# Will this change to a Trainium2 kernel pass its check?

The kernel runs 3 model parts in a row (eva02, sana, gemma270) on the 8 cores of one Trainium2 chip. It is written with Tile and Bass and kept as a source tree under src/, which a build step joins into one file. The check builds it, runs it in the instruction-level simulator with the race detector on, and compares the outputs with a reference. The source before the change passes.

## The change

~~~diff
--- a/src/eva02/qkv.py
+++ b/src/eva02/qkv.py
@@ -1,6 +1,5 @@
 from concourse import mybir
 ACT = mybir.ActivationFunctionType
-OP = mybir.AluOpType
 BANKS = {("q", 0): 6, ("k", 0): 7, ("q", 1): 2, ("k", 1): 3}
 def project(m, L, g, cols):
     w = {n: m.stream.use("e_qkv", i) for i, n in enumerate("qk")}
@@ -13,14 +12,9 @@
             marks[n] = m.nc.tensor.matmul(m.psum.bank(BANKS[n, g]), w[n][:, k, :], L.hT[:, k, g * 512 : (g + 1) * 512], start=k == 0, stop=k == 7)
     marks = {n: m.pe.mark(inst) for n, inst in marks.items()}
     for n in "kq":
-        lane = m.dve if (n, g) == ("q", 1) else m.act
-        lane.wait(marks[n], cols.ready)
-        dst, bank, bias = L.raw[n][:, g * 512 : (g + 1) * 512], BANKS[n, g], cols.col(f"eva02_b_{n}", 0)
-        if lane is m.act:
-            inst = m.nc.scalar.activation(dst, m.psum.bank(bank), ACT.Identity, bias=bias, scale=1.0)
-        else:
-            inst = m.nc.vector.tensor_scalar(dst, m.psum.bank(bank), bias, None, OP.add)
-        mark = lane.mark(inst)
+        m.act.wait(marks[n], cols.ready)
+        dst, bank = L.raw[n][:, g * 512 : (g + 1) * 512], BANKS[n, g]
+        mark = m.act.mark(m.nc.scalar.activation(dst, m.psum.bank(bank), ACT.Identity, bias=cols.col(f"eva02_b_{n}", 0), scale=1.0))
         m.bank_free(mark, bank)
         L.raw_at[n, g] = mark
 def project_v(m, L, tile):
~~~

## Review

The diff moves the ("q", 1) evacuation from the vector lane to the scalar lane in src/eva02/qkv.py. This look is to show the whole file: which names remain in use, whether OP is used elsewhere in it, and who reads L.raw and L.raw_at.

~~~text
$ cat -n src/eva02/qkv.py | sed -n '1,70p'
1	from concourse import mybir
2	ACT = mybir.ActivationFunctionType
3	OP = mybir.AluOpType
4	BANKS = {("q", 0): 6, ("k", 0): 7, ("q", 1): 2, ("k", 1): 3}
5	def project(m, L, g, cols):
6	    w = {n: m.stream.use("e_qkv", i) for i, n in enumerate("qk")}
7	    for n in "qk":
8	        m.bank_wait(BANKS[n, g])
9	    marks = {}
10	    for k in range(8):
11	        m.pe.wait(L.hT_at[g][k])
12	        for n in "kq":
13	            marks[n] = m.nc.tensor.matmul(m.psum.bank(BANKS[n, g]), w[n][:, k, :], L.hT[:, k, g * 512 : (g + 1) * 512], start=k == 0, stop=k == 7)
14	    marks = {n: m.pe.mark(inst) for n, inst in marks.items()}
15	    for n in "kq":
16	        lane = m.dve if (n, g) == ("q", 1) else m.act
17	        lane.wait(marks[n], cols.ready)
18	        dst, bank, bias = L.raw[n][:, g * 512 : (g + 1) * 512], BANKS[n, g], cols.col(f"eva02_b_{n}", 0)
19	        if lane is m.act:
20	            inst = m.nc.scalar.activation(dst, m.psum.bank(bank), ACT.Identity, bias=bias, scale=1.0)
21	        else:
22	            inst = m.nc.vector.tensor_scalar(dst, m.psum.bank(bank), bias, None, OP.add)
23	        mark = lane.mark(inst)
24	        m.bank_free(mark, bank)
25	        L.raw_at[n, g] = mark
26	def project_v(m, L, tile):
27	    bank, w = 6 + tile // 4, m.stream.use("e_qkv", 2)
28	    if tile % 4 == 0:
29	        m.bank_wait(bank)
30	    out = m.psum.bank(bank)[:, (tile % 4) * 128 : (tile % 4 + 1) * 128]
31	    for k in range(8):
32	        inst = m.nc.tensor.matmul(out, L.hT[:, k, tile * 128 : (tile + 1) * 128], w[:, k, :], start=k == 0, stop=k == 7)
33	    L.v_done = m.pe.mark(inst)
34	    if tile % 4 == 3:
35	        keep_v(m, L, tile // 4, bank)
36	def keep_v(m, L, g, bank):
37	    m.act.wait(L.v_done, L.va_ones)
38	    src = m.psum.bank(bank).rearrange("p (t h e) -> p t h e", t=4, h=2)
39	    for h in range(2):
40	        L.va_at = m.act.mark(m.nc.scalar.copy(L.va[:, g * 4 : g * 4 + 4, h, 0:64], src[:, :, h, :]))
41	    m.bank_free(L.va_at, bank)
~~~

Inside qkv.py, OP occurs on lines 3 and 22, both touched by the diff; L.raw_at is written at 25 and its readers are not there. This look asks how the source tree is laid out: which files exist in src/, so that the lane class can be found.

~~~text
$ wc -l src/*
    1 src/NAME
  206 src/build.py
   57 src/common/arena.py
  113 src/common/consts.py
   21 src/common/dense.py
   72 src/common/exchange.py
   77 src/common/machine.py
   26 src/common/norm.py
    3 src/common/order.py
   21 src/common/pair.py
   59 src/common/stream.py
   40 src/common/turn.py
    6 src/common/warm.py
   94 src/eva02/attend.py
   11 src/eva02/config.py
   47 src/eva02/ffn.py
   36 src/eva02/hidden.py
   60 src/eva02/layer.py
   42 src/eva02/norm_in.py
   38 src/eva02/peaks.py
   59 src/eva02/plan.py
   37 src/eva02/project.py
   41 src/eva02/qkv.py
   25 src/eva02/rope.py
   43 src/eva02/tokens.py
   75 src/gemma270/attend.py
   10 src/gemma270/cache.py
    8 src/gemma270/config.py
   83 src/gemma270/ffn.py
   17 src/gemma270/layer.py
   70 src/gemma270/plan.py
   29 src/gemma270/project.py
   60 src/gemma270/qkv.py
   29 src/gemma270/rms.py
   15 src/gemma270/tables.py
   12 src/main.py
   14 src/sana/config.py
   39 src/sana/ffn.py
   23 src/sana/layer.py
   36 src/sana/mix.py
   15 src/sana/norm_in.py
   46 src/sana/plan.py
   28 src/sana/project.py
   48 src/sana/qkv.py
   97 src/schedule.py
 1989 total
~~~

What do the lanes, marks, waits and bank_free in src/common/machine.py do?

~~~text
$ cat -n src/common/machine.py | sed -n '1,77p'
1	from contextlib import contextmanager
2	from concourse import mybir
3	from src.common import arena
4	class Lane:
5	    def __init__(self, tc, engine, name):
6	        self.e = engine
7	        self.sem = tc.alloc_semaphore(f"{name}_count")
8	        self.n, self.seen, self.section = 0, {}, None
9	    def enter(self, section):
10	        self.n, self.section = 0, section
11	        self.seen = {k: v for k, v in self.seen.items() if k[1] is None}
12	    def mark(self, inst):
13	        inst.then_inc(self.sem, 1)
14	        self.n += 1
15	        return (self.sem, self.n, self.section)
16	    @property
17	    def so_far(self):
18	        return (self.sem, self.n, self.section)
19	    def wait(self, *marks):
20	        for m in marks:
21	            if isinstance(m, list):
22	                self.wait(*m)
23	            elif m is not None and m[2] in (None, self.section):
24	                sem, value, section = m
25	                key = (id(sem), section)
26	                if self.seen.get(key, 0) < value:
27	                    self.e.wait_ge(sem, value)
28	                    self.seen[key] = value
29	class Batch:
30	    def __init__(self, tc, name):
31	        self.sem = tc.alloc_semaphore(name)
32	        self.n = 0
33	    def add(self, lane, out, in_):
34	        lane.e.dma_start(out=out, in_=in_).then_inc(self.sem, 16)
35	        self.n += 16
36	    @property
37	    def all(self):
38	        return (self.sem, self.n, None)
39	class Machine:
40	    def __init__(self, tc, ins):
41	        nc = tc.nc
42	        self.tc, self.nc, self.ins = tc, nc, ins
43	        self.pe = Lane(tc, nc.tensor, "pe")
44	        self.act = Lane(tc, nc.scalar, "act")
45	        self.dve = Lane(tc, nc.vector, "dve")
46	        self.pool = Lane(tc, nc.gpsimd, "pool")
47	        self.sp = Lane(tc, nc.sync, "sp")
48	        self.lanes = (self.pe, self.act, self.dve, self.pool, self.sp)
49	        self.sbuf = arena.Sbuf(nc)
50	        self.psum = arena.Psum(nc)
51	        self.const = {}
52	        self.stream = None
53	        self.exchange = None
54	    @contextmanager
55	    def section(self, name):
56	        done = {}
57	        for lane in self.lanes:
58	            lane.enter(name)
59	        self.psum.free = [None] * 8
60	        before = {i.name for i in self.nc.all_instructions()}
61	        with self.tc.tile_critical(name=name, done=done):
62	            self.also, self.named = {}, []
63	            yield self
64	            body = [i for i in self.nc.all_instructions() if i.name not in before]
65	            mine = [*self.sbuf.touched(body), self.psum.t[:], *self.named]
66	            for lane in self.lanes[:4]:
67	                if lane.n:
68	                    done[(lane.sem, lane.n)] = mine
69	            for (sem, value, _), tensors in self.also.items():
70	                done[(sem, value)] = tensors
71	    def preload(self, function):
72	        self.nc.scalar.preload_act_table(getattr(mybir.ActivationFunctionType, function))
73	    def bank_wait(self, bank):
74	        self.pe.wait(self.psum.free[bank])
75	    def bank_free(self, mark, *banks):
76	        for b in banks:
77	            self.psum.free[b] = mark
~~~

eva02's readers are still to be seen. This look asks for each place in src/eva02 that reads raw, raw_at, bank_wait or bank_free.

~~~text
$ grep -rnE 'raw|bank_|BANKS|qkv|\.count|v_done|va_ones' src/eva02
src/eva02/tokens.py:37:            m.bank_wait(bank)
src/eva02/tokens.py:43:            m.bank_free(L.trig_ready, bank)
src/eva02/norm_in.py:6:TURN_BANKS = ((0, 1, 2, 3), (4, 5, 0, 1))
src/eva02/norm_in.py:25:    for bank in TURN_BANKS[g]:
src/eva02/norm_in.py:26:        m.bank_wait(bank)
src/eva02/norm_in.py:31:        out = m.psum.half_words(TURN_BANKS[g][k // 2])[:, at : at + 128]
src/eva02/norm_in.py:42:        L.hT_at[g] += turn.out_scaled(m, lane, TURN_BANKS[g][i], pieces, L.turned[g, i])
src/eva02/layer.py:3:from src.eva02 import attend, ffn, hidden, norm_in, project, qkv, rope, tokens
src/eva02/layer.py:12:    L.va_ones = pool.mark(g.memset(L.va, 1.0))
src/eva02/layer.py:18:    L.scored, L.rounded, L.raw_at, L.products_at, L.turn_free, L.turns, L.arm_at, L.row_at, L.peak_at, L.mix_at = {}, {}, {}, {}, [None, None], 0, {}, {}, {}, {}
src/eva02/layer.py:31:    qkv.project(m, L, 0, cols)
src/eva02/layer.py:38:    qkv.project(m, L, 1, cols)
src/eva02/project.py:26:        m.bank_free(done, half)
src/eva02/rope.py:2:from src.eva02.qkv import BANKS
src/eva02/rope.py:5:    x = L.raw[n][:, g * 512 : (g + 1) * 512]
src/eva02/rope.py:7:    dve.wait(L.raw_at[n, g], L.trig_ready, L.turn_free[L.turns % 2])
src/eva02/rope.py:14:    bank, at, t = BANKS[n, g], slice(g * 512, (g + 1) * 512), m.nc.tensor
src/eva02/rope.py:17:    m.bank_wait(bank)
src/eva02/rope.py:24:    m.bank_free([a, b], bank)
src/eva02/plan.py:12:        self.raw = {"q": w.put("qb", [128, C.TOKENS], BF16), "k": w.put("kb", [128, C.TOKENS], BF16)}
src/eva02/plan.py:49:    out = [Load("e_qkv", [(i * 1024, [128, 8, 128], w[n].rearrange("(p k) n -> p k n", k=8)) for i, n in enumerate("qkv")])]
src/eva02/peaks.py:8:        m.bank_wait(pair + half)
src/eva02/peaks.py:17:        m.bank_free(mark, *((pair, pair + 1) if whole else (pair + half,)))
src/eva02/peaks.py:29:    m.bank_wait(bank)
src/eva02/peaks.py:37:    m.bank_free(mark, bank)
src/eva02/ffn.py:23:        m.bank_free(act, banks[0])
src/eva02/ffn.py:26:        m.bank_free(done, banks[1])
src/eva02/attend.py:2:from src.eva02 import peaks, qkv
src/eva02/attend.py:5:SUM_BANKS = {0: (4, 5), 1: (6, 7)}
src/eva02/attend.py:11:        m.bank_wait(pair + half)
src/eva02/attend.py:17:    m.bank_free(mark, pair, pair + 1)
src/eva02/attend.py:23:        bank = SUM_BANKS[h][q // 4]
src/eva02/attend.py:26:            m.bank_wait(bank)
src/eva02/attend.py:35:        bank = SUM_BANKS[h][half]
src/eva02/attend.py:41:        m.bank_free(L.mix_at[h, half], bank)
src/eva02/attend.py:46:        m.bank_wait(half)
src/eva02/attend.py:57:        m.bank_free(L.mixT_at[-1], half)
src/eva02/attend.py:63:        qkv.project_v(m, L, tile)
src/eva02/attend.py:64:    m.stream.done("e_qkv", L.v_done)
src/eva02/attend.py:65:    L.early_free = [L.v_done]
(52 lines in all)
~~~

The layer driver decides the engine order around the moved instruction. What does src/eva02/layer.py issue before and after the g = 1 projection?

~~~text
$ cat -n src/eva02/layer.py | sed -n '1,60p'
1	from src.common import pair, warm
2	from src.eva02 import config as C
3	from src.eva02 import attend, ffn, hidden, norm_in, project, qkv, rope, tokens
4	def fill(m, L):
5	    g, pool = m.nc.gpsimd, m.pool
6	    pool.wait(pool.so_far)
7	    for n, value in (("q", 0.0), ("k", -1.0)):
8	        for h in range(2):
9	            other = slice(64 - 64 * h, 128 - 64 * h)
10	            pool.wait(pool.mark(g.memset(L.arm[n][other, h, :], value)))
11	    L.arm_filled = pool.so_far
12	    L.va_ones = pool.mark(g.memset(L.va, 1.0))
13	def clear_old(m, L):
14	    for g in range(2):
15	        m.dve.mark(m.nc.vector.memset(L.zhT[0 : C.OLD, g, C.HID_KT - 1, :], 0.0))
16	def begin(m, L):
17	    L.rstd_at, L.z_at, L.turned, L.hT_at = {}, {}, {}, {0: [], 1: []}
18	    L.scored, L.rounded, L.raw_at, L.products_at, L.turn_free, L.turns, L.arm_at, L.row_at, L.peak_at, L.mix_at = {}, {}, {}, {}, [None, None], 0, {}, {}, {}, {}
19	    L.p_at, L.p_free = [None] * 3, [None] * 3
20	def projections(m, L, cols, strided):
21	    act, dve = m.act, m.dve
22	    norm_in.stats(m, L, range(0, 4))
23	    norm_in.join(m, L, 0)
24	    norm_in.stats(m, L, range(4, 5))
25	    norm_in.normalize(m, L, 0)
26	    norm_in.stats(m, L, range(5, 8))
27	    norm_in.join(m, L, 1)
28	    norm_in.transposes(m, L, 0)
29	    norm_in.leave(m, L, 0, strided, [act] * 4)
30	    norm_in.normalize(m, L, 1)
31	    qkv.project(m, L, 0, cols)
32	    norm_in.transposes(m, L, 1)
33	    for n in "kq":
34	        rope.products(m, L, n, 0)
35	    norm_in.leave(m, L, 1, strided, [act, dve, dve, act])
36	    for n in "kq":
37	        rope.combine(m, L, n, 0)
38	    qkv.project(m, L, 1, cols)
39	    for n in "kq":
40	        rope.products(m, L, n, 1)
41	    for n in "kq":
42	        rope.combine(m, L, n, 1)
43	def rest(m, L, cols, rows, with_half, meanwhile):
44	    clear_old(m, L)
45	    marks = project.project(m, L, rows)
46	    project.residual(m, L, marks, lambda: meanwhile(0))
47	    project.turn_own(m, L, cols)
48	    ffn.gate_up(m, L, rows)
49	    L.zh_at, L.zhT_at = {}, {}
50	    hidden.normalize(m, L, 1)
51	    meanwhile(1)
52	    warm.keep(m, 3, 3, L.half_at[1])
53	    hidden.turned(m, L, 1, cols, (4, 5, 6), (m.act, m.dve, m.act))
54	    hidden.normalize(m, L, 0)
55	    own_turned = lambda half: half == 0 and hidden.turned(m, L, 0, cols, (7, 4, 5), (m.act, m.dve, m.act))
56	    marks = ffn.down(m, L, rows, 1, 0, own_turned)
57	    part_at = pair.send_sums(m, "part", L.part_peer, L.part, C.SPANS, marks, 0)
58	    m.stream.hold("s_o0", part_at)
59	    marks = ffn.down(m, L, rows, 0, 2)
60	    L.y_at = pair.finish(m, L.x1, L.part_peer, part_at, L.y, C.SPANS, marks, 2, with_half)
~~~

Rope likely reads the raw tiles. On which engines does src/eva02/rope.py read them, and with which waits?

~~~text
$ cat -n src/eva02/rope.py | sed -n '1,25p'
1	from concourse import mybir
2	from src.eva02.qkv import BANKS
3	OP = mybir.AluOpType
4	def products(m, L, n, g):
5	    x = L.raw[n][:, g * 512 : (g + 1) * 512]
6	    v, dve = m.nc.vector, m.dve
7	    dve.wait(L.raw_at[n, g], L.trig_ready, L.turn_free[L.turns % 2])
8	    slot = L.turns % 2
9	    at = slice(g * 512, (g + 1) * 512)
10	    dve.mark(v.tensor_tensor(L.t1[:, slot, :], x, L.cosT[:, at], OP.mult))
11	    L.products_at[n, g] = (slot, dve.mark(v.tensor_tensor(L.t2[:, slot, :], x, L.sinT[:, at], OP.mult)))
12	    L.turns += 1
13	def combine(m, L, n, g):
14	    bank, at, t = BANKS[n, g], slice(g * 512, (g + 1) * 512), m.nc.tensor
15	    slot, done = L.products_at[n, g]
16	    m.pe.wait(done, m.const["eye_at"])
17	    m.bank_wait(bank)
18	    t.matmul(m.psum.bank(bank), m.const["eye"], L.t1[:, slot, :], start=True, stop=False)
19	    summed = L.turn_free[slot] = m.pe.mark(t.matmul(m.psum.bank(bank), m.const["swap"], L.t2[:, slot, :], start=False, stop=True))
20	    m.act.wait(summed, L.arm_filled)
21	    a = m.act.mark(m.nc.scalar.copy(L.arm[n][0:64, 0, at], m.psum.bank(bank)[0:64, :]))
22	    m.dve.wait(summed, L.arm_filled)
23	    b = m.dve.mark(m.nc.vector.tensor_copy(L.arm[n][64:128, 1, at], m.psum.bank(bank)[64:128, :]))
24	    m.bank_free([a, b], bank)
25	    L.arm_at[n, g] = [a, b]
~~~

Hazards named: a DVE read of raw q losing its wait; DVE reads of cols that leaned on the removed cols.ready wait; bank 2 reuse; ACT queue order; lane counts. How does src/common/consts.py set ready?

~~~text
$ cat -n src/common/consts.py | sed -n '56,113p'
56	    def row(self, name, a, b):
57	        part, col = self.at[name]
58	        self.m.pe.wait(self.loaded, self.m.const["hot_at"])
59	        return self.m.const["hot"][:, part // 32, :], self.t[:, col + a : col + b]
60	class Columns:
61	    def __init__(self, m, shelf, group, names):
62	        self.m, self.at, self.group = m, {}, group
63	        total = 0
64	        for name, n in names:
65	            self.at[name] = (total, n)
66	            total += n
67	        self.total = total
68	        self.raw = shelf.put(f"stage_{group}", [128, 128], BF16)
69	        self.t = shelf.put(f"cols_{group}", [128, total], FP32)
70	    def clear(self):
71	        self.zeroed = self.m.pool.mark(self.m.nc.gpsimd.memset(self.raw, 0.0))
72	    def load(self, lane):
73	        batch = Batch(self.m.tc, f"cols_{self.group}")
74	        lane.wait(self.zeroed)
75	        for name, (at, n) in self.at.items():
76	            source = self.m.ins[name]
77	            if len(source.shape) == 2:
78	                source = source[0, :]
79	            whole = source.shape[0] // 128
80	            batch.add(lane, self.raw[at : at + whole, :], source[0 : whole * 128].rearrange("(n p) -> n p", p=128))
81	            if whole < n:
82	                batch.add(lane, self.raw[at + whole : at + n, :], source[-128 + source.shape[0] :].unsqueeze(0))
83	        self.loaded = batch.all
84	    def turn(self, bank):
85	        m = self.m
86	        m.pe.wait(self.loaded, m.const["eye_at"])
87	        m.bank_wait(bank)
88	        out = m.psum.half_words(bank, self.total)
89	        done = m.pe.mark(m.nc.tensor.transpose(out, self.raw[0 : self.total, :], m.const["eye"][0 : self.total, 0 : self.total]))
90	        m.act.wait(done)
91	        self.ready = m.act.mark(m.nc.scalar.copy(self.t, out))
92	        m.bank_free(self.ready, bank)
93	    def col(self, name, i):
94	        at, n = self.at[name]
95	        assert i < n
96	        return self.t[:, at + i : at + i + 1]
97	class Strided:
98	    def __init__(self, m, shelf, gain, shift):
99	        self.m, self.names = m, (gain, shift)
100	        self.raw = shelf.put("strided_raw", [128, 2, 8], BF16)
101	        self.t = shelf.put("strided", [128, 2, 8], FP32)
102	    def load(self, lane):
103	        batch = Batch(self.m.tc, "strided")
104	        for i, name in enumerate(self.names):
105	            batch.add(lane, self.raw[:, i, :], self.m.ins[name].rearrange("(p k) -> p k", k=8))
106	        self.loaded = batch.all
107	    def widen(self):
108	        self.m.act.wait(self.loaded)
109	        self.strided_at = self.m.act.mark(self.m.nc.scalar.copy(self.t, self.raw))
110	    def gain(self, k):
111	        return self.t[:, 0, k : k + 1]
112	    def shift(self, k):
113	        return self.t[:, 1, k : k + 1]
~~~

The sections decide what Tile orders for the lanes. Where does src/schedule.py open the section with projections?

~~~text
$ cat -n src/schedule.py | sed -n '1,80p'
1	from src.common import consts, order
2	from src.common.arena import Shelf
3	from src.common.exchange import Exchange
4	from src.common.machine import Machine
5	from src.common.stream import Stream
6	from src.eva02 import attend, layer as eva02, project, tokens
7	from src.eva02.plan import Plan as EvaPlan, loads as eva_loads
8	from src.gemma270 import cache, layer as gemma, tables as gemma_tables
9	from src.gemma270.plan import Plan as GemmaPlan, cols as gemma_cols, load_cache, loads as gemma_loads
10	from src.sana import layer as sana, norm_in
11	from src.sana.plan import Plan as SanaPlan, loads as sana_loads
12	EVA_COLS = [("eva02_g_m", 8), ("eva02_b_m", 8), ("eva02_g_hid", 11), ("eva02_b_hid", 11), ("eva02_b_q", 1), ("eva02_b_k", 1), ("eva02_b_v", 1)]
13	SANA_COLS = [("sana_g_a", 9), ("sana_b_a", 9), ("sana_g_m", 9), ("sana_b_m", 9), ("sana_b_q", 9), ("sana_b_mup", 12)]
14	ROWS = [("eva02_b_gate", 0, 0), ("sana_b_o", 0, 1344), ("eva02_b_up", 32, 0), ("sana_b_mdown", 32, 1344)]
15	ROWS += [("sana_b_k", 64, 0), ("sana_b_v", 64, 1152), ("eva02_b_o", 96, 0), ("eva02_b_down", 96, 1024)]
16	def store(nc, out, sent, own, a=0, b=128):
17	    if b == 128:
18	        nc.sync.dma_start(out=order.blocks(out[:, :])[0], in_=own)
19	    target = out[:, :].rearrange("(p s) d -> p s d", s=8)
20	    source = sent.rearrange("(s p) d -> p s d", s=8)
21	    nc.sync.dma_start(out=target[a:b, 1:8], in_=source[a:b, 1:8], cond=nc.sync.partition_id() == 0)
22	def program(tc, ins, outs):
23	    nc = tc.nc
24	    y0_all = nc.dram_tensor("y0_all", [1024, 1024], outs[0].dtype)[:, :]
25	    y1_all = nc.dram_tensor("y1_all", [1024, 1152], outs[0].dtype)[:, :]
26	    m = Machine(tc, ins)
27	    m.stream, m.exchange = Stream(m), Exchange(m)
28	    m.stream.plan(eva_loads(ins) + sana_loads(ins) + gemma_loads(ins))
29	    E = EvaPlan(m)
30	    S = SanaPlan(m, E.y)
31	    G = GemmaPlan(m, S.y)
32	    shelf = Shelf(m.sbuf, "c", "const")
33	    consts.place(m, shelf)
34	    cols = consts.Columns(m, shelf, "e", EVA_COLS)
35	    scols = consts.Columns(m, shelf, "s", SANA_COLS)
36	    gcols = consts.Columns(m, shelf, "g", gemma_cols())
37	    rows = consts.Rows(m, shelf, 2496)
38	    strided = consts.Strided(m, shelf, "eva02_g_a", "eva02_b_a")
39	    with m.section("eva02"):
40	        consts.load(m, m.act)
41	        tokens.load_trig(m, E)
42	        tokens.load_all(m, E, "e_qkv")
43	        consts.build(m)
44	        for x in (cols, scols, gcols):
45	            x.clear()
46	        strided.load(m.act)
47	        cols.load(m.act)
48	        eva02.begin(m, E)
49	        eva02.fill(m, E)
50	        tokens.tables(m, E)
51	        strided.widen()
52	        cols.turn(3)
53	        eva02.projections(m, E, cols, strided)
54	        hello = m.exchange.hello(E.arm_at["q", 1])
55	        attend.run(m, E, cols, rows.clear)
56	        m.preload("Silu")
57	        m.stream.issue(upto=m.stream.loads[14].name)
58	        m.sp.wait(hello)
59	        load_cache(m, G, "k", E.early_free)
60	        tokens.load_own(m, E)
61	        rows.load(m.sp, ROWS)
62	        scols.load(m.sp)
63	        gcols.load(m.sp)
64	        project.trade(m, E)
65	        scols.turn(3)
66	        gcols.turn(4)
67	        turn_keys = lambda groups, banks, lane=m.act: [cache.turn_keys(m, G, n, bank, lane) for n, bank in zip(groups, banks)]
68	        beside_norm = lambda i: turn_keys(*(((0, 1, 2), (4, 5, 6)), ((3, 4, 5), (2, 3, 7)))[i])
69	        eva02.rest(m, E, cols, rows, lambda half, mark: norm_in.moments(m, S, half, mark), beside_norm)
70	        load_cache(m, G, "v", [E.recv_at])
71	        m.stream.issue(upto="s_up0")
72	    with m.section("sana"):
73	        m.preload("Gelu_apprx_tanh")
74	        there = []
75	        def beside_norm():
76	            there.append(m.exchange.to_first("y0", y0_all, E.y, E.y_at))
77	            turn_keys((6, 7), (6, 0))
78	        def beside_state():
79	            turn_keys((8, 9), (4, 5), m.dve)
80	            gemma_tables.build(m, G, gcols)
~~~

The attend step follows projections on the same lanes. Does src/eva02/attend.py read cols or reuse banks 2 and 3, and with which waits on the vector engine?

~~~text
$ cat -n src/eva02/attend.py | sed -n '1,80p'
1	from concourse import mybir
2	from src.eva02 import peaks, qkv
3	OP = mybir.AluOpType
4	ACT = mybir.ActivationFunctionType
5	SUM_BANKS = {0: (4, 5), 1: (6, 7)}
6	def scores(m, L, step):
7	    h, tile = divmod(step, 8)
8	    pair = 2 * (step % 2)
9	    for half in range(2):
10	        m.pe.wait(L.row_at[h, half])
11	        m.bank_wait(pair + half)
12	        lhs = L.arm["k"][:, h, tile * 128 : (tile + 1) * 128]
13	        inst = m.nc.tensor.matmul(m.psum.bank(pair + half), lhs, L.arm["q"][:, h, half * 512 : half * 512 + 512], start=True, stop=True)
14	    m.act.wait(m.pe.mark(inst), L.p_free[step % 3])
15	    src = m.psum.banks(pair, 2).rearrange("p a b -> p (a b)")
16	    mark = m.act.mark(m.nc.scalar.activation(L.p[:, step % 3, :], src, ACT.Exp, bias=m.const["zero"][:, 0:1], scale=0.125))
17	    m.bank_free(mark, pair, pair + 1)
18	    L.p_at[step % 3] = mark
19	def values(m, L, step):
20	    h, tile = divmod(step, 8)
21	    m.pe.wait(L.p_at[step % 3], L.va_at)
22	    for q in range(8):
23	        bank = SUM_BANKS[h][q // 4]
24	        first = tile == 0 and q % 4 == 0
25	        if first:
26	            m.bank_wait(bank)
27	        out = m.psum.bank(bank)[:, (q % 4) * 65 : (q % 4) * 65 + 65]
28	        lhs = L.p[:, step % 3, q * 128 : (q + 1) * 128]
29	        inst = m.nc.tensor.matmul(out, lhs, L.va[:, tile, h, 0:65], start=first, stop=tile == 7, skip_group_check=True)
30	    L.p_free[step % 3] = m.pe.mark(inst)
31	def divide(m, L, h):
32	    v, dve = m.nc.vector, m.dve
33	    dve.wait(L.p_free[(h * 8 + 7) % 3])
34	    for half in range(2):
35	        bank = SUM_BANKS[h][half]
36	        src = m.psum.bank(bank, 260).rearrange("p (q e) -> p q e", e=65)
37	        over = L.over[:, h, half * 4 : half * 4 + 4]
38	        dve.wait(dve.mark(v.reciprocal(over, src[:, :, 64])))
39	        dst = L.mix[:, half * 4 : half * 4 + 4, h * 64 : h * 64 + 64]
40	        L.mix_at[h, half] = dve.mark(v.tensor_tensor(dst, src[:, :, 0:64], over.unsqueeze(2).to_broadcast([128, 4, 64]), OP.mult))
41	        m.bank_free(L.mix_at[h, half], bank)
42	def turn_mix(m, L, cols):
43	    L.mixT_at = []
44	    for half, lane in ((0, m.act), (1, m.dve)):
45	        m.pe.wait(L.mix_at[0, half], L.mix_at[1, half])
46	        m.bank_wait(half)
47	        ps = m.psum.half_words(half, 512)
48	        for i in range(4):
49	            inst = m.nc.tensor.transpose(ps[:, i * 128 : (i + 1) * 128], L.mix[:, half * 4 + i, :], m.const["eye"])
50	        lane.wait(m.pe.mark(inst))
51	        dst, bias = L.mixT[:, half * 512 : half * 512 + 512], cols.col("eva02_b_v", 0)
52	        if lane is m.act:
53	            inst = m.nc.scalar.activation(dst, ps, ACT.Identity, bias=bias, scale=1.0)
54	        else:
55	            inst = m.nc.vector.tensor_scalar(dst, ps, bias, None, OP.add)
56	        L.mixT_at.append(lane.mark(inst))
57	        m.bank_free(L.mixT_at[-1], half)
58	def run(m, L, cols, after_rows):
59	    for tile in range(8):
60	        peaks.find(m, L, 0, tile, 2 * (tile % 3))
61	        if tile == 4:
62	            peaks.round_peaks(m, L, 0, 0)
63	        qkv.project_v(m, L, tile)
64	    m.stream.done("e_qkv", L.v_done)
65	    L.early_free = [L.v_done]
66	    peaks.move_peaks(m, L, 0, 0, 6)
67	    peaks.score(m, L, 1, 0, 4)
68	    peaks.round_peaks(m, L, 0, 1)
69	    peaks.move_peaks(m, L, 0, 1, 7)
70	    peaks.reduce(m, L, 1, 0, 4, False)
71	    after_rows()
72	    scores(m, L, 0)
73	    scores(m, L, 1)
74	    peaks.find(m, L, 1, 1, 6, False)
75	    for step in range(16):
76	        values(m, L, step)
77	        if step < 6:
78	            scores(m, L, step + 2)
79	            peaks.find(m, L, 1, step + 2, 6, False)
80	            if step == 2:
~~~

turn_mix lets the vector lane read eva02_b_v at attend.py 51 to 55 with no wait on cols.ready, so it leans on earlier waits; rope.py 7 gives one through raw_at. The scalar lane gains one increment in the eva02 section and the vector lane loses one. Is there a literal count in src/ that waits on a lane semaphore apart from Lane.wait?

~~~text
$ grep -rnE 'wait_ge|\.n\b|so_far|then_inc|\.seen' src
src/common/stream.py:56:                lane.e.dma_start(out=self.view(load, part), in_=source).then_inc(self.sems[load.slot], 16)
src/common/machine.py:8:        self.n, self.seen, self.section = 0, {}, None
src/common/machine.py:10:        self.n, self.section = 0, section
src/common/machine.py:11:        self.seen = {k: v for k, v in self.seen.items() if k[1] is None}
src/common/machine.py:13:        inst.then_inc(self.sem, 1)
src/common/machine.py:14:        self.n += 1
src/common/machine.py:15:        return (self.sem, self.n, self.section)
src/common/machine.py:17:    def so_far(self):
src/common/machine.py:18:        return (self.sem, self.n, self.section)
src/common/machine.py:26:                if self.seen.get(key, 0) < value:
src/common/machine.py:27:                    self.e.wait_ge(sem, value)
src/common/machine.py:28:                    self.seen[key] = value
src/common/machine.py:32:        self.n = 0
src/common/machine.py:34:        lane.e.dma_start(out=out, in_=in_).then_inc(self.sem, 16)
src/common/machine.py:35:        self.n += 16
src/common/machine.py:38:        return (self.sem, self.n, None)
src/common/machine.py:67:                if lane.n:
src/common/machine.py:68:                    done[(lane.sem, lane.n)] = mine
src/common/exchange.py:64:        s.wait_ge(there, (s.partition_id() == 0) * total)
src/eva02/layer.py:6:    pool.wait(pool.so_far)
src/eva02/layer.py:11:    L.arm_filled = pool.so_far
~~~

The grep found no literal lane count: of its two wait_ge calls, machine.py 27 takes semaphore and value from a mark, and exchange.py 64 waits on there. The k evacuation on qkv.py 20 already uses Identity. What does the check return for the changed kernel?

## Verdict

1. The change moves the q, g = 1 evacuation (bank 2 into raw q) from the vector to the scalar lane. OP leaves qkv.py, where line 22 was its one use.
2. Raw q read: rope.py 7 waits on raw_at, now a scalar mark; both steps lie in one section, so machine.py 23 keeps it.
3. Bank 2: qkv.py 24 stores that mark, and rope.py 17 makes the tensor engine wait before overwriting.
4. Weightiest: attend.py 51 to 55 lets the vector lane read cols without waiting on cols.ready. The ready mark (consts.py 91) comes from the scalar lane before projections (schedule.py 52, 53). The vector wait on raw_at in rope.py 7 has a higher count on that semaphore, so it covers the read. Closed.
5. Queue: the scalar lane waits for the k mark, then for the q mark of the same matmul loop (qkv.py 10 to 14); that loop's inputs precede both. No cycle.
6. Counts: Lane.mark computes them and the grep found no literal lane count. Identity with bias already serves q and k for g = 0.

Forecast: passes.

## The check

~~~text
tile_stack_eva02_sana_gemma270.py: 43 modules, 1821 lines
Relative error of output 0 in the simulator: 4.702e-03
Relative error of output 1 in the simulator: 4.269e-03
Relative error of output 2 in the simulator: 5.582e-03
1 passed
~~~

## What the pass rests on

The check passed, as forecast. The safety rests on the vector wait for raw_at of q, group 1 in rope.py 7, since writer and reader now lie on two engines. Where in the library is RaceCondition described, and what must overlap for it?

~~~text
$ grep -rnE 'RaceCondition|race_detect|SemaphoreRace|vector clock|uninitialized' lib/concourse
(library or docs, not printed)
~~~

The library grep runs beside this one. Do the docs say whether the race detector judges by missing order alone, or by accesses that overlap in time, and which report comes first when a read is early?

~~~text
$ grep -rnE '[Rr]ace detector|RaceCondition|happens-before|vector clock' docs
(library or docs, not printed)
~~~

How do the changed evacuation and the waits on raw_at now read in src/eva02?

~~~text
$ grep -rnE 'raw_at|m\.act\.wait\(marks' src/eva02
src/eva02/layer.py:18:    L.scored, L.rounded, L.raw_at, L.products_at, L.turn_free, L.turns, L.arm_at, L.row_at, L.peak_at, L.mix_at = {}, {}, {}, {}, [None, None], 0, {}, {}, {}, {}
src/eva02/rope.py:7:    dve.wait(L.raw_at[n, g], L.trig_ready, L.turn_free[L.turns % 2])
src/eva02/ffn.py:21:        m.act.wait(marks["gate"], silu_free[n % 2])
src/eva02/qkv.py:15:        m.act.wait(marks[n], cols.ready)
src/eva02/qkv.py:19:        L.raw_at[n, g] = mark
~~~

The library lists RaceCondition in race_detector.pyi lines 41 to 54, and the docs grep gave no page on which of a missing order and an early read is reported first. rope.py 7 holds the one wait on raw_at in src/eva02. What does the check report when just the q, group 1 wait there is gone?

The wait in rope.py line 7 on raw_at for q, group 1 holds the vector engine back until the scalar engine has written raw q columns 512 to 1023 at qkv.py line 17. Before the change that writer was the vector engine itself. Without the wait, the vector engine keeps the k, group 1 mark, set before the q activation, and the slot 1 mark of combine for q, group 0, which comes earlier still. Neither orders the q write before the two products that read it, so the race detector should report an unordered write and read of e_qb.

~~~diff
--- a/src/eva02/rope.py
+++ b/src/eva02/rope.py
@@ -4,7 +4,7 @@
 def products(m, L, n, g):
     x = L.raw[n][:, g * 512 : (g + 1) * 512]
     v, dve = m.nc.vector, m.dve
-    dve.wait(L.raw_at[n, g], L.trig_ready, L.turn_free[L.turns % 2])
+    dve.wait(None if (n, g) == ("q", 1) else L.raw_at[n, g], L.trig_ready, L.turn_free[L.turns % 2])
     slot = L.turns % 2
     at = slice(g * 512, (g + 1) * 512)
     dve.mark(v.tensor_tensor(L.t1[:, slot, :], x, L.cosT[:, at], OP.mult))
~~~

The build succeeds, and the run ends with RaceCondition between the scalar activation that writes e_qb for group 1 (qkv.py 17) and a vector product that reads it (rope.py 10 or 11). No deadlock.

~~~text
tile_stack_eva02_sana_gemma270.py: 43 modules, 1821 lines
E   concourse.bass_interp.WorkerRaceCondition: Worker process crashed during simulation: 1 (exit code 1), 2 (exit code 1), 3 (exit code 1), 4 (exit code 1), 5 (exit code 1), 6 (exit code 1), 7 (exit code 1), 8 (exit code 1)
E   Worker 1 raised bass_rust.RaceCondition: Single-core race (core 0)
E   READ(timed_kernel/e_qb_99) without proper synchronization with prior op WRITE(timed_kernel/e_qb_99) which is Activation instruction #42, but this READ is only synchronized with Activation instructions through #41.
E   Prior Instruction I-534 : ACT Activation wait:S[pe_count]>=19 out=[dt.bfloat16@timed_kernel/e_qb_99_set+512:[[1024, 128], [1, 512]]] in=[dt.float32@banks_set+1024:[[4096, 128], [1, 512]], dt.float32@timed_kernel/c_cols_e_202_set+38:[[41, 128], [1, 1]], 1, 0] func=ActivationFunctionType.Identity  update:S[act_count]++1 layer=timed_kernel
E   Current Instruction I-538 : DVE TensorTensor out=[dt.bfloat16@timed_kernel/e_t1_101_set+512:[[1024, 128], [1, 512]]] in=[dt.bfloat16@timed_kernel/e_qb_99_set+512:[[1024, 128], [1, 512]], dt.bfloat16@timed_kernel/e_cosT_97_set+512:[[1024, 128], [1, 512]]] op=AluOpType.mult  update:S[dve_count]++1 layer=timed_kernel
E   Prior WRITE AP: PhysicalAccessPattern(ap=[[1024, 128], [1, 512]], offset=512, dtype=dt.bfloat16, dynamic_ap_info=None, memref='timed_kernel/e_qb_99', memsetref='timed_kernel/e_qb_99_set', shape_register=None, bass_ap=None)
E   Current READ AP: PhysicalAccessPattern(ap=[[1024, 128], [1, 512]], offset=512, dtype=dt.bfloat16, dynamic_ap_info=None, memref='timed_kernel/e_qb_99', memsetref='timed_kernel/e_qb_99_set', shape_register=None, bass_ap=None)
E   Shadow view of prior WRITE:375
E   Shadow view of current READ:375
E   Prior Instruction Traceback:
E     File "test_sim_stack_eva02_sana_gemma270.py", line 1161, in test_tile_stack_eva02_sana_gemma270
E       _rtest()
E     File "test_sim_stack_eva02_sana_gemma270.py", line 867, in test_tile_stack_eva02_sana_gemma270
E       _ret = tile_stack_eva02_sana_gemma270_kernel(tc, ins, outs)
E     File "src/main.py:12, in tile_stack_eva02_sana_gemma270_kernel
E       schedule__program(tc, ins, outs)
E     File "src/schedule.py:53, in schedule__program
E       eva02_layer__projections(m, E, cols, strided)
E     File "src/eva02/layer.py:38, in eva02_layer__projections
E       eva02_qkv__project(m, L, 1, cols)
E     File "src/eva02/qkv.py:17, in eva02_qkv__project
E       mark = m.act.mark(m.nc.scalar.activation(dst, m.psum.bank(bank), eva02_qkv__ACT.Identity, bias=cols.col(f"eva02_b_{n}", 0), scale=1.0))
E   Current Instruction Traceback:
E     File "test_sim_stack_eva02_sana_gemma270.py", line 1161, in test_tile_stack_eva02_sana_gemma270
E       _rtest()
E     File "test_sim_stack_eva02_sana_gemma270.py", line 867, in test_tile_stack_eva02_sana_gemma270
E       _ret = tile_stack_eva02_sana_gemma270_kernel(tc, ins, outs)
E     File "src/main.py:12, in tile_stack_eva02_sana_gemma270_kernel
E       schedule__program(tc, ins, outs)
E     File "src/schedule.py:53, in schedule__program
E       eva02_layer__projections(m, E, cols, strided)
E     File "src/eva02/layer.py:40, in eva02_layer__projections
E       eva02_rope__products(m, L, n, 1)
E     File "src/eva02/rope.py:10, in eva02_rope__products
E       dve.mark(v.tensor_tensor(L.t1[:, slot, :], x, L.cosT[:, at], eva02_rope__OP.mult))
E   caused by RuntimeError: in instruction I-538: OpDebugInfo(OpDebugInfoData { op_name: None, tensorizer_id: None, filename: Some("tile_stack_eva02_sana_gemma270.py"), lineno: Some(1069), bass_funcname: Some("eva02_rope__products"), kernel_name: Some("test_tile_stack_eva02_sana_gemma270:timed_kernel"), 
E   (The other workers' errors are in this exception's `raised`, and on stderr.)
1 failed
~~~

## Why

After the change, the scalar lane writes columns 512 to 1023 of e_qb at qkv.py line 17, and its act_count mark is stored in L.raw_at["q", 1]. The vector lane waits on that mark at rope.py line 7 before the products on lines 10 and 11 read those columns. With that one wait removed, the run ended in RaceCondition: the read at rope.py line 10 was synchronized with Activation instructions only through #41, while the write was #42. The runs do not isolate the release of bank 2 or the vector read of cols in attend.py. In these runs, the kernel passed where the vector products of q, group 1 waited on the mark of whichever lane had written that half of e_qb, and failed where the scalar lane wrote it and that wait was gone.

Read before the verdict: src/eva02/qkv.py:1-70, src/common/machine.py:1-77, src/eva02/layer.py:1-60, src/eva02/rope.py:1-25, src/common/consts.py:56-113, src/schedule.py:1-80, src/eva02/attend.py:1-80.
